# Will this change to a Trainium2 kernel pass its check?

The kernel runs 3 model parts in a row (aimv2, helium, llama1b) on the 8 cores of one Trainium2 chip. It is written with Tile and Bass and kept as a source tree under src/, which a build step joins into one file. The check builds it, runs it in the instruction-level simulator with the race detector on, and compares the outputs with a reference. The source before the change passes.

## The change

~~~diff
--- a/src/common/arena.py
+++ b/src/common/arena.py
@@ -24,7 +24,7 @@
     fold=(2, 6, 2, 2), out=(2, 3, 3, 3),
 )
 HELIUM = SimpleNamespace(
-    norm=(1, 0), raw=((6, 7), (6, 7), (4, 5)), swapped=(4, 5, 7), scores=((6, 7), (6, 7), (4, 5)), weights=(0, 1), project=(2, 5, 7),
+    norm=(1, 0), raw=((6, 7), (6, 7), (4, 5)), swapped=(3, 5, 7), scores=((6, 7), (6, 7), (4, 5)), weights=(0, 1), project=(2, 5, 7),
 )
 LLAMA1B = SimpleNamespace(chain=3, qkv=2, past=2, values=2, keys=(6, 2, 6, 2))
 class Arena:
--- a/src/schedule.py
+++ b/src/schedule.py
@@ -80,9 +80,9 @@
         (multiply, a, 1), (warm, 7, 2), (turn, a, 1), (down, a, 1, dve, act), (send_down, a, 1),
         (sq, a, 2, dve), (up, a, 2, 0), (h_weights.twice, b), (sums, a, 2), (roots, a, 2), scale(dve, 0, 0, range(4)), (halve, a, 2), (activate, a, 2),
         (up, a, 2, 1), (sq, a, 3, act), scale(dve, 0, 0, range(4, 8)), (multiply, a, 2), (h_weights.angles, b, (4, 5)), (warm, 2, 3), (turn, a, 2),
-        scale(dve, 0, 1, range(8)), scale(act, 1, 0, range(8)), (warm, 2, 4),
+        scale(dve, 0, 1, range(8)), scale(act, 1, 0, range(8)), (warm, 2, 6),
         (a_fold.run, a, 1), (a_fold.send, a, 1), (h_weights.add_up, b, 0), scale(dve, 1, 1, range(8)), (project, a, 0), (down, a, 2, act, act), (send_down, a, 2),
-        (up, a, 3, 0), (sums, a, 3), (roots, a, 3), (h_weights.add_up, b, 1), (halve, a, 3), (activate, a, 3), (up, a, 3, 1, range(4)), (send_x1, a, 0),
+        (up, a, 3, 0), (sums, a, 3), (roots, a, 3), (h_weights.add_up, b, 1), (halve, a, 3), (up, a, 3, 1, range(4)), (send_x1, a, 0),
     ]
 def helium(k, a, b, c):
     act, dve = k.act, k.dve
@@ -93,29 +93,28 @@
     mix = lambda t: [(h_att.mix, b, t, 0), (h_att.mix, b, t, 1), (h_att.send, b, t, 0), (h_att.send, b, t, 1)]
     return [
         (sq, a, b, 0, act), (h_loads.load_back, b, [a.zR[0]]), (l_loads.load_queries, c, [a.zR[0]]),
-        (products, a, b, 0, 0), (rounded, b, 0, 0), (sums, b, 0), (roots, b, 0), (products, a, b, 0, 1), (swap, b, 0, 0), (products, a, b, 0, 2), (rounded, b, 0, 1), (rotate, b, 0, 0),
+        (products, a, b, 0, 0), (rounded, b, 0, 0), (sums, b, 0), (roots, b, 0), (a_up.activate, a, 3), (products, a, b, 0, 1), (swap, b, 0, 0), (products, a, b, 0, 2), (rounded, b, 0, 1), (rotate, b, 0, 0),
         (up, a, 3, 1, range(4, 6)), (swap, b, 0, 1), (values, b, 0), (spread, b, 0), (up, a, 3, 1, range(6, 8)), (table, b, 0), (rotate, b, 0, 1), (warm, 4, 2),
-        (scores, b, 0, 0), (scores, b, 0, 1), (exponents, b, 0, 0), (exponents, b, 0, 1), (fold, a, 2), (a_fold.turn_rows, a, 1, 3), (warm, 4, 2),
-        (divide, b, 0, 0), (divide, b, 0, 1), (weights, b, 0, 0, dve), (weights, b, 0, 1, act), (a_up.multiply, a, 3), (warm, 4, 1), (h_att.mix, b, 0, 0), (h_att.mix, b, 0, 1), (send_z, a, 2), (h_att.send, b, 0, 0), (h_att.send, b, 0, 1), (a_fold.copy_rows, a, 1, dve, 3), (turn, a, 3), (warm, 6, 2),
+        (scores, b, 0, 0), (scores, b, 0, 1), (exponents, b, 0, 0), (exponents, b, 0, 1), (a_fold.turn_rows, a, 1, 3), (warm, 4, 3),
+        (divide, b, 0, 0), (divide, b, 0, 1), (weights, b, 0, 0, dve), (weights, b, 0, 1, act), (a_up.multiply, a, 3), (warm, 4, 1), *mix(0), (fold, a, 2), (a_fold.copy_rows, a, 1, dve, 3), (send_z, a, 2), (turn, a, 3), (warm, 6, 2),
         (down, a, 3, dve, act), (a_up.squares, a, 0, act), (up, a, 0, 0), (a_up.sums, a, 0), (a_up.roots, a, 0), (a_up.halve, a, 0), (a_up.activate, a, 0),
         (send_down, a, 3),
-        (h_project.run, a, b, 0), (l_loads.load_front, c, [b.mixb[0]]), (l_enter.send, b, c), (l_qkv.tables, c, 4),
+        (h_project.run_first, a, b, 0), (warm, 3, 4), (h_project.run_heads, b, 0, (0, 1)), (l_loads.load_front, c, [b.mixb[0]]), (l_enter.send, b, c), (l_qkv.tables, c, 4),
         (sq, a, b, 1, dve), (products, a, b, 1, 0), (rounded, b, 1, 0), (sums, b, 1), (roots, b, 1),
         (products, a, b, 1, 1), (swap, b, 1, 0), (products, a, b, 1, 2), (rounded, b, 1, 1), (rotate, b, 1, 0), (swap, b, 1, 1), (values, b, 1),
-        (spread, b, 1), (table, b, 1), (rotate, b, 1, 1), (fold, a, 3), (send_z, a, 3),
-        (scores, b, 1, 0), (scores, b, 1, 1), (warm, 2, 1),
-        (exponents, b, 1, 0), (exponents, b, 1, 1),
-        (l_loads.load_cache, c, "k", [0, 1], [c.xR, a.ys[3]]), (l_loads.load_cache, c, "v", [0, 1], [c.xR]), (l_loads.load_back, c, [c.xR]), (l_enter.turn, c), (a_fold.turn_rows, a, 2, 1), (l_enter.gain, c), (a_fold.copy_rows, a, 2, act, 1),
-        (l_qkv.products, c, 0), (l_enter.sums, c), (divide, b, 1, 0), (divide, b, 1, 1), (l_enter.roots, c), (l_qkv.scale_tables, c), (l_qkv.products, c, 1),
+        (spread, b, 1), (table, b, 1), (rotate, b, 1, 1),
+        (l_loads.load_cache, c, "k", [0, 1], [c.xR, a.ys[3]]), (l_loads.load_cache, c, "v", [0, 1], [c.xR]), (l_loads.load_back, c, [c.xR]),
+        (warm, 2, 1), (l_enter.turn, c), (l_enter.gain, c), (fold, a, 3), (send_z, a, 3), (scores, b, 1, 0), (scores, b, 1, 1), (l_qkv.products, c, 0), (l_enter.sums, c), (exponents, b, 1, 0), (exponents, b, 1, 1), (l_enter.roots, c),
+        (a_fold.turn_rows, a, 2, 1), (l_qkv.scale_tables, c), (a_fold.copy_rows, a, 2, act, 1), (divide, b, 1, 0), (divide, b, 1, 1), (l_qkv.products, c, 1),
         (l_qkv.rotate, c), (weights, b, 1, 0, act), (weights, b, 1, 1, act), (up, a, 0, 1),
         (sq, a, b, 2, dve), (products, a, b, 2, 0), (rounded, b, 2, 0), (a_up.multiply, a, 0), *mix(1), (warm, 7, 2), keys[0], (turn, a, 0), (products, a, b, 2, 1), (sums, b, 2), (roots, b, 2),
         (swap, b, 2, 0), (rotate, b, 2, 0), (l_scores.spread, c), (products, a, b, 2, 2), (rounded, b, 2, 1), keys[1], (swap, b, 2, 1), (values, b, 2), (spread, b, 2), (table, b, 2),
         (rotate, b, 2, 1), keys[2], keys[3], (outputs.send_y1, b, 0), (outputs.store_y0, a, 1, 2), (a_fold.turn_rows, a, 3, 0), (scores, b, 2, 0), (scores, b, 2, 1), (l_scores.scores, c), (a_fold.copy_rows, a, 3, act, 0),
         (exponents, b, 2, 0), (l_scores.exponents, c), (exponents, b, 2, 1), (a_down.products, a, 0), (a_down.copy, a, 0, act, act), (warm, 2, 1), (divide, b, 2, 0), (l_scores.divide, c), (divide, b, 2, 1), (l_mix.turn, c),
         (weights, b, 2, 0, act), (weights, b, 2, 1, dve), (l_mix.values, c), (h_att.mix, b, 2, 0), (h_att.mix, b, 2, 1), (l_mix.lift, c),
-        (h_att.send, b, 2, 0), (h_att.send, b, 2, 1), (l_mix.send, c), (send_down, a, 0), (outputs.store_y1, 0), (outputs.store_y0, a, 3),
-        (h_project.run, a, b, 1), (outputs.send_y1, b, 1), (h_project.run_first, a, b, 2), (h_project.run_heads, b, 2, (0, 1)), (outputs.send_y1, b, 2),
-        (fold, a, 0), (l_project.run_first, b, c), (a_fold.rows, a, 0), (l_project.run_rest, b, c), (outputs.send_y0, a), (outputs.send_y2, c),
+        (send_down, a, 0), (h_att.send, b, 2, 0), (h_att.send, b, 2, 1), (l_mix.send, c), (outputs.store_y1, 0), (outputs.store_y0, a, 3),
+        (h_project.run, a, b, 1), (outputs.send_y1, b, 1), (fold, a, 0), (h_project.run_first, a, b, 2), (a_fold.rows, a, 0), (h_project.run_heads, b, 2, (0, 1)), (outputs.send_y0, a), (outputs.send_y1, b, 2),
+        (l_project.run_first, b, c), (l_project.run_rest, b, c), (outputs.send_y2, c),
         (outputs.close,), (outputs.store_last, a, b, c),
     ]
 
~~~

## Review

The change moves HELIUM.swapped[0] from 4 to 3, takes activate of tile 3 out of the aimv2 list and reorders the helium list. What does src/common/arena.py say about how these numbers place tiles?

~~~text
$ cat -n src/common/arena.py | sed -n '1,80p'
1	from types import SimpleNamespace
2	from src.common.types import BF16, F32, P
3	SLAB = 207 * 1024
4	BANKS = 8
5	K = 1024
6	ENTRY, ENTRY_KEYS, ENTRY_END = 0, 16 * K, 24 * K
7	WEIGHTS1, WEIGHTS1_END = 24 * K, 49 * K
8	WORK1, WORK1_END = 49 * K, 88 * K
9	SOFTMAX1 = WORK1
10	HEADS1 = WORK1 + 8 * K
11	HIDDEN1, HIDDEN1_END = WORK1 + 12 * K, WORK1 + 12 * K + 7040
12	DOWN1 = WORK1_END - 11 * K
13	WEIGHTS2, WEIGHTS2_END = 88 * K, 112 * K
14	TWIN2, TWIN2_END = WEIGHTS2 + 8 * K, WEIGHTS2 + 16 * K
15	WORK2, WORK2_END = 112 * K, 132 * K
16	CONSTS, CONSTS_END = 132 * K, 136 * K
17	RECEIVE, RECEIVE_END = 136 * K, 205 * K
18	GAINS, GAINS_END = 205 * K, 206 * K
19	assert GAINS_END <= SLAB
20	AIMV2 = SimpleNamespace(
21	    rows=(0, 1, 2, 3), q=4, k=5, v=6, table=7,
22	    scores=(0, 1, 2, 3), weights=(4, 7), mix=(5, 6), project=(7, 1, 2, 3),
23	    gate=(4, 4, 6, 4), up=(5, 5, 7, 5), hidden=(0, 1), third=(3, 4, 6, 4), down=((6, 7), (2, 3), (2, 3), (2, 3)),
24	    fold=(2, 6, 2, 2), out=(2, 3, 3, 3),
25	)
26	HELIUM = SimpleNamespace(
27	    norm=(1, 0), raw=((6, 7), (6, 7), (4, 5)), swapped=(4, 5, 7), scores=((6, 7), (6, 7), (4, 5)), weights=(0, 1), project=(2, 5, 7),
28	)
29	LLAMA1B = SimpleNamespace(chain=3, qkv=2, past=2, values=2, keys=(6, 2, 6, 2))
30	class Arena:
31	    def __init__(self, nc, stack):
32	        self.nc = nc
33	        self.slab = stack.enter_context(nc.sbuf_tensor("slab", [P, SLAB // 2], BF16))
34	        self.base = nc.sbuf_base - SLAB
35	        self.bank = [stack.enter_context(nc.psum_tensor(f"bank{i}", [P, 512], F32)) for i in range(BANKS)]
36	        self.used = {}
37	    def place(self, name, shape, dtype, at, end=SLAB):
38	        size = 2 if dtype == BF16 else 4
39	        for n in shape[1:]:
40	            size *= n
41	        assert at % 64 == 0 and at + size <= end, (name, at, size, end)
42	        tensor = self.nc.alloc_sbuf_tensor_at(name, list(shape), dtype, offset=self.base + at)
43	        self.used[name] = (at, at + size)
44	        return tensor, -(-(at + size) // 64) * 64
45	    def lay(self, places, at, end, prefix=""):
46	        out = {}
47	        for name, (shape, dtype) in places.items():
48	            out[name], at = self.place(prefix + name, shape, dtype, at, end)
49	        return out, at
50	def wide(bank):
51	    return bank.bitcast(BF16)
~~~

The arena hands out raw PSUM banks by number, with swapped indexed per tile (probably t) and gate, up and down by tile. Which order of steps does src/schedule.py give before the change, and how are steps bound to functions?

~~~text
$ cat -n src/schedule.py | sed -n '1,80p'
1	from contextlib import ExitStack
2	from src import outputs
3	from src.aimv2 import attention as a_att
4	from src.aimv2 import fold as a_fold
5	from src.aimv2 import loads as a_loads
6	from src.aimv2 import mlp_down as a_down
7	from src.aimv2 import mlp_up as a_up
8	from src.aimv2 import norm as a_norm
9	from src.aimv2 import plan as a_plan
10	from src.aimv2 import project as a_project
11	from src.aimv2 import qkv as a_qkv
12	from src.common import arena, consts, exchange, gains
13	from src.common.core import Core
14	from src.common.play import CUT, play
15	from src.common.warm import warm
16	from src.helium import attention as h_att
17	from src.helium import loads as h_loads
18	from src.helium import norm as h_norm
19	from src.helium import plan as h_plan
20	from src.helium import project as h_project
21	from src.helium import qkv as h_qkv
22	from src.helium import weights as h_weights
23	from src.llama1b import cache as l_cache
24	from src.llama1b import enter as l_enter
25	from src.llama1b import loads as l_loads
26	from src.llama1b import mix as l_mix
27	from src.llama1b import plan as l_plan
28	from src.llama1b import project as l_project
29	from src.llama1b import qkv as l_qkv
30	from src.llama1b import scores as l_scores
31	def run(tc, ins, outs):
32	    with ExitStack() as stack:
33	        k = Core(tc, ins, outs, stack)
34	        a = a_plan.Plan(k.arena)
35	        b = h_plan.Plan(k.arena, a.receive_end)
36	        c = l_plan.Plan(k.arena, b.work_end, b.receive_end)
37	        k.gains = gains.Gains(k.arena, k.consts.end, arena.CONSTS_END)
38	        k.gathered = outputs.Gathered(k.nc, outs)
39	        buffers = [x[:] for x in a.received + b.received + c.received] + [x[:, :] for x in k.gathered.received]
40	        with exchange.opened(tc, buffers, 32) as k.exchange, tc.manual_schedule():
41	            play(k, "enter", enter(k, a, b, c))
42	            play(k, "aimv2", aimv2(k, a, b, c))
43	            play(k, "helium", helium(k, a, b, c))
44	def enter(k, a, b, c):
45	    dve = k.dve
46	    turn, copy, squares = a_norm.turn, a_norm.copy, a_norm.squares
47	    return [
48	        (a_loads.load_entry, a),
49	        (consts.first,), (warm, 7, 3), CUT,
50	        (consts.rest,), (h_weights.constants, b), CUT,
51	        (a_loads.load_mlp, a), (a_loads.load_own, a), (h_project.load_own, b), (l_loads.load_angles, c),
52	        (warm, 7, 4), (turn, a, 0), (copy, a, 0, dve), (squares, a, 0), (warm, 6, 2), (turn, a, 1), (copy, a, 1, dve), (squares, a, 1), (warm, 6, 2),
53	        (turn, a, 2), (copy, a, 2, dve), (squares, a, 2), (warm, 6, 2), (turn, a, 3), (copy, a, 3, dve), (squares, a, 3), CUT,
54	        (gains.turn, 7), (warm, 6, 5), CUT,
55	        (a_norm.roots, a),
56	    ]
57	def aimv2(k, a, b, c):
58	    act, dve = k.act, k.dve
59	    scores, exponents, copy, mix, send_mix = a_att.scores, a_att.exponents, a_att.copy, a_att.mix, a_att.send
60	    divide, weights = a_att.divide, a_att.weights
61	    project, send_x1 = a_project.run, a_project.send
62	    gain = lambda lane, w, tiles: (a_up.gains, a, lane, w, tiles)
63	    scale = lambda lane, half, part, tiles: (h_weights.scale, b, lane, half, part, tiles)
64	    sq, up, sums, roots = a_up.squares, a_up.products, a_up.sums, a_up.roots
65	    halve, activate, multiply, turn, down, send_down = a_up.halve, a_up.activate, a_up.multiply, a_up.turn, a_down.run, a_down.send
66	    queries, keys, values = a_qkv.copy_queries, a_qkv.copy_keys, a_qkv.copy_values
67	    return [
68	        (a_qkv.gains_qk, a), (a_qkv.gains_v, a), (a_norm.diagonals, a), (a_qkv.products_qk, a),
69	        (a_qkv.products_v, a, range(6)), (queries, a, 1, 1), (keys, a), (queries, a, 2, 2),
70	        (scores, a, 1), (a_qkv.products_v, a, (6, 7)), (scores, a, 2), (scores, a, 3), (exponents, a, 1), (values, a),
71	        (queries, a, 0, 1), (scores, a, 0), (exponents, a, 2),
72	        (warm, 4, 2), (divide, a, 1), (weights, a, 1), (exponents, a, 3), (warm, 5, 2), (copy, a, 1, dve), (mix, a, 1), (send_mix, a, 1),
73	        (divide, a, 2), (weights, a, 2), (warm, 6, 1), (copy, a, 2, act), (exponents, a, 0), (mix, a, 2), (send_mix, a, 2),
74	        (divide, a, 3), (weights, a, 3), (warm, 5, 2), (copy, a, 3, dve), (mix, a, 3), (send_mix, a, 3),
75	        (divide, a, 0), gain(dve, a.wg, range(8)), gain(act, a.wu, range(4)), (warm, 4, 3),
76	        (project, a, 1), (send_x1, a, 1), (weights, a, 0), (copy, a, 0, act), (warm, 5, 4), (mix, a, 0), (send_mix, a, 0), (warm, 7, 2),
77	        (project, a, 2), (send_x1, a, 2), (warm, 7, 3), (project, a, 3), (send_x1, a, 3),
78	        (h_loads.load_front, b, [a.mixR[2]]), (h_loads.load_rest, b, [a.mixR[2]]), gain(act, a.wu, range(4, 8)), (gains.widen,), (warm, 7, 4),
79	        (sq, a, 1, dve), (up, a, 1, 0, range(4)), (sums, a, 1), (roots, a, 1), (up, a, 1, 0, range(4, 8)), (halve, a, 1), (activate, a, 1), (up, a, 1, 1),
80	        (multiply, a, 1), (warm, 7, 2), (turn, a, 1), (down, a, 1, dve, act), (send_down, a, 1),
~~~

The arena tables show swapped of tile 0 and gate of tile 3 both on bank 4 before the change. How do the helpers of src/aimv2/mlp_up.py order their accesses?

~~~text
$ cat -n src/aimv2/mlp_up.py | sed -n '1,71p'
1	from src.aimv2.config import EPS, GAIN_M, HID, HIDDEN, KT, STAT, turn_of
2	from src.common import norms
3	from src.common.arena import AIMV2, wide
4	from src.common.types import ACT, ALU, P
5	GATE, UP, TURN = AIMV2.gate, AIMV2.up, AIMV2.hidden
6	def gains(k, p, lane, w, tiles):
7	    for i in tiles:
8	        g = k.consts.gains1[:, GAIN_M + i : GAIN_M + i + 1]
9	        if lane is k.act:
10	            n = lane.add(k.nc.scalar.activation(w[:, i, :], w[:, i, :], ACT.Copy, scale=g))
11	        else:
12	            n = lane.add(lane.engine.tensor_scalar(w[:, i, :], w[:, i, :], g, None, ALU.mult))
13	        p.at["gained", id(w), i] = n
14	    lane.over(w)
15	def squares(k, p, t, lane):
16	    p.at["squared", t] = norms.square(k, lane, p.sq[t][:], p.x1R[t][:])
17	    lane.over(p.x1R[t], p.sq[t])
18	def products(k, p, t, part, tiles=range(KT)):
19	    nc, (number, w) = k.nc, ((GATE[t], p.wg), (UP[t], p.wu))[part]
20	    bank = k.bank[number]
21	    if tiles[0] == 0:
22	        k.take(k.pe, number)
23	    for j in tiles:
24	        k.pe.wait(p.at.get(("gained", id(w), j)))
25	        inst = nc.tensor.matmul(bank[:, 0:HIDDEN], p.x1R[t][:, j, :], w[:, j, :], start=j == 0, stop=j == KT - 1)
26	    p.at["multiplied", t, part] = k.pe.add(inst)
27	    k.pe.over(p.x1R[t], w, bank)
28	def sums(k, p, t):
29	    p.at["summed", t] = norms.sums(k, TURN[turn_of(t) % 2], p.sq[t], STAT, p.at["squared", t])
30	def roots(k, p, t):
31	    p.at["rooted", t] = norms.root(k, TURN[turn_of(t) % 2], p.mean[t], p.rh[t], 4 * EPS, p.at["summed", t])
32	def halve(k, p, t):
33	    k.dve.wait(p.at["rooted", t])
34	    p.at["halved", t] = k.dve.add(k.nc.vector.scalar_tensor_tensor(p.c[t][:], p.rh[t][:], 2.0, p.rh[t][:], ALU.mult, ALU.mult))
35	    k.dve.over(p.rh[t], p.c[t])
36	def activate(k, p, t):
37	    nc, i = k.nc, turn_of(t) % 2
38	    gate = k.bank[GATE[t]]
39	    k.take(k.act, ("tanh", i))
40	    k.act.wait(p.at["multiplied", t, 0], p.at["rooted", t])
41	    n = k.act.add(nc.scalar.activation(p.tanh[i][:], gate[:, 0:HIDDEN], ACT.Tanh, scale=p.rh[t][:]))
42	    k.act.over(p.rh[t])
43	    k.take(k.dve, ("gate", i))
44	    k.dve.wait(n)
45	    n = k.dve.add(nc.vector.scalar_tensor_tensor(p.gate[i][:], p.tanh[i][:], 1.0, gate[:, 0:HIDDEN], ALU.add, ALU.mult))
46	    p.at["gated", t] = k.give(n, GATE[t], ("tanh", i))
47	    k.dve.over(gate, p.tanh[i], p.gate[i])
48	def multiply(k, p, t):
49	    nc, i = k.nc, turn_of(t) % 2
50	    up = k.bank[UP[t]]
51	    k.take(k.dve, ("hid", i))
52	    k.dve.wait(p.at["multiplied", t, 1], p.at["gated", t], p.at["halved", t])
53	    for j, (first, w) in enumerate(HID):
54	        cols = slice(first, first + w)
55	        n = k.dve.add(nc.vector.scalar_tensor_tensor(p.hid[i][:, cols], up[:, cols], p.c[t][:], p.gate[i][:, cols], ALU.mult, ALU.mult))
56	        p.at["hidden", t, j] = n
57	    k.give(n, UP[t], ("gate", i))
58	    k.dve.over(up, p.gate[i], p.c[t], p.hid[i])
59	def turn(k, p, t):
60	    nc, i = k.nc, turn_of(t) % 2
61	    for j, (first, w) in enumerate(HID):
62	        number = (TURN[i], TURN[1 - i], AIMV2.third[t])[j]
63	        out = wide(k.bank[number])[0:w, 0:P]
64	        k.take(k.pe, number)
65	        k.pe.wait(p.at["hidden", t, j])
66	        n = k.pe.add(nc.tensor.transpose(out, p.hid[i][:, first : first + w], k.consts.ident[:]))
67	        k.act.wait(n)
68	        p.at["turned", t, j] = k.give(k.act.add(nc.scalar.copy(p.hidT[t][0:w, j, :], out)), number)
69	        k.act.over(k.bank[number], p.hidT[t])
70	    k.give(n, ("hid", i))
71	    k.pe.over(p.hid[i])
~~~

These helpers call wait, add and over on the lanes k.act, k.dve and k.pe. What do they do in src/common/lanes.py?

~~~text
$ cat -n src/common/lanes.py | sed -n '1,54p'
1	from contextlib import contextmanager
2	from dataclasses import dataclass
3	@dataclass(frozen=True)
4	class Mark:
5	    lane: "Lane"
6	    section: int
7	    n: int
8	def flat(marks):
9	    for m in marks:
10	        if isinstance(m, tuple):
11	            yield from flat(m)
12	        elif m is not None:
13	            yield m
14	class Lane:
15	    def __init__(self, tc, engine, name):
16	        self.engine, self.sem = engine, tc.alloc_semaphore(name)
17	        self.n, self.section, self.done = 0, 0, None
18	    def begin(self, section, done):
19	        self.n, self.section, self.done = 0, section, done
20	    def add(self, inst):
21	        inst.then_inc(self.sem, 1)
22	        self.n += 1
23	        return Mark(self, self.section, self.n)
24	    def wait(self, *marks):
25	        last = {}
26	        for m in flat(marks):
27	            if m.section == self.section and m.n > last.get(m.lane.sem.num, m).n - 1:
28	                last[m.lane.sem.num] = m
29	        for m in last.values():
30	            self.engine.wait_ge(m.lane.sem, m.n)
31	    def over(self, *tensors):
32	        self.done.setdefault((self.sem, self.n), []).extend(t[:] for t in tensors)
33	class Lanes:
34	    def __init__(self, tc):
35	        nc = tc.nc
36	        self.tc, self.sections = tc, 0
37	        self.touched = {}
38	        self.pe = Lane(tc, nc.tensor, "pe")
39	        self.act = Lane(tc, nc.scalar, "act")
40	        self.dve = Lane(tc, nc.vector, "dve")
41	        self.pool = Lane(tc, nc.gpsimd, "pool")
42	        self.all = (self.pe, self.act, self.dve, self.pool)
43	    @contextmanager
44	    def section(self, name):
45	        self.sections += 1
46	        self.touched.clear()
47	        done = {}
48	        for lane in self.all:
49	            lane.begin(self.sections, done)
50	        with self.tc.tile_critical(name=name, done=done):
51	            yield
52	            for lane in self.all:
53	                if lane.n:
54	                    lane.over(*self.touched.values())
~~~

In mlp_up.py, products and turn call k.take before their first write to a bank. What does src/common/core.py do in take?

~~~text
$ cat -n src/common/core.py | sed -n '1,28p'
1	from src.common.arena import Arena
2	from src.common.consts import Consts
3	from src.common.lanes import Lanes
4	from src.common.stream import Stream
5	class Core(Lanes):
6	    def __init__(self, tc, ins, outs, stack):
7	        super().__init__(tc)
8	        self.nc, self.ins, self.outs = tc.nc, ins, outs
9	        self.arena = Arena(tc.nc, stack)
10	        self.bank = self.arena.bank
11	        self.consts = Consts(self.arena, self.touched)
12	        self.stream = Stream(tc)
13	        self.exchange = None
14	        self.held, self.busy = {}, set()
15	    def take(self, lane, *names):
16	        self.wait_for(lane, *names)
17	        for name in names:
18	            if isinstance(name, int):
19	                assert name not in self.busy, f"bank {name} is still in use"
20	                self.busy.add(name)
21	    def wait_for(self, lane, *names):
22	        assert not self.busy & set(names), f"of banks {names} one is still in use"
23	        lane.wait(*(self.held.get(name) for name in names))
24	    def give(self, mark, *names):
25	        for name in names:
26	            self.held[name] = mark
27	            self.busy.discard(name)
28	        return mark
~~~

HELIUM.swapped is used by the helium qkv steps. How does src/helium/qkv.py use the swapped and raw banks?

~~~text
$ cat -n src/helium/qkv.py | sed -n '1,69p'
1	from src.common import matmul
2	from src.common.arena import HELIUM
3	from src.common.types import ACT, ALU, P
4	from src.helium.config import HEADS, KT, z_tile
5	from src.helium.weights import key_or_value, queries
6	RAW, SWAPPED = HELIUM.raw, HELIUM.swapped
7	Q = HEADS * P
8	def products(k, a, b, t, part):
9	    nc, (first, second) = k.nc, RAW[t]
10	    received, z = z_tile(a, t)
11	    if part < 2:
12	        k.take(k.pe, RAW[t][part])
13	    k.pe.wait(*(b.at.get(("added", min(part, 1), j)) for j in range(KT)))
14	    if part == 0:
15	        for h in range(HEADS):
16	            cols = slice(h * P, (h + 1) * P)
17	            inst = matmul.accumulate(nc, k.bank[first][:, cols], [(queries(b, j, h), z[:, j, :]) for j in range(KT)])
18	    elif part == 1:
19	        inst = matmul.accumulate(nc, k.bank[second][:, P : 2 * P], [(z[:, j, :], key_or_value(b, j, 1)) for j in range(KT)])
20	    else:
21	        inst = matmul.accumulate(nc, k.bank[second][:, 0:P], [(key_or_value(b, j, 0), z[:, j, :]) for j in range(KT)])
22	    b.at["multiplied", t, part] = k.pe.add(inst)
23	    k.pe.over(received, (b.wq, b.wkv)[part > 0], k.bank[RAW[t][part > 0]])
24	def rounded(k, b, t, part):
25	    bank, cols = k.bank[RAW[t][part]], slice(part * Q, part * Q + (Q, P)[part])
26	    if part == 0:
27	        k.take(k.act, ("qkb", t % 2))
28	    k.act.wait(b.at["multiplied", t, 2 * part])
29	    b.at["rounded", t, part] = k.act.add(k.nc.scalar.copy(b.qkb[t % 2][:, cols], bank[:, 0 : (Q, P)[part]]))
30	    k.act.over(bank, b.qkb[t % 2])
31	def swap(k, b, t, part):
32	    number, cols, n = (SWAPPED[t], RAW[t][0])[part], slice(part * Q, part * Q + (Q, P)[part]), (Q, P)[part]
33	    k.take(k.pe, number)
34	    k.pe.wait(b.at["rounded", t, part])
35	    mark = k.pe.add(k.nc.tensor.matmul(k.bank[number][:, 0:n], k.consts.swap[:], b.qkb[t % 2][:, cols], start=True, stop=True))
36	    b.at["swapped", t, part] = k.give(mark, ("qkb", t % 2))
37	    k.pe.over(b.qkb[t % 2], k.bank[number])
38	def values(k, b, t):
39	    bank = k.bank[RAW[t][1]]
40	    k.act.wait(b.at["multiplied", t, 2], b.at["rooted", t])
41	    b.at["scaled", t] = k.act.add(k.nc.scalar.activation(b.v[:, t, :], bank[:, P : 2 * P], ACT.Copy, scale=b.r[t][:]))
42	    k.act.over(bank, b.v, b.r[t])
43	def rotate(k, b, t, part):
44	    nc, dve, n = k.nc, k.dve, (HEADS, 1)[part]
45	    tokens, slots = slice(t * P, (t + 1) * P), slice(part * HEADS, part * HEADS + n)
46	    raw, swapped = RAW[t][part], (SWAPPED[t], RAW[t][0])[part]
47	    heads = lambda number: k.bank[number][:, 0 : n * P].rearrange("p (h c) -> p h c", h=n)
48	    table = lambda i: b.angles[:, i, tokens].unsqueeze(1).to_broadcast([P, n, P])
49	    k.take(dve, ("turned", part), "angles")
50	    dve.wait(b.at["rounded", t, part], b.at["scaled", t] if part else None)
51	    mark = dve.add(nc.vector.tensor_tensor(b.turnA[:, slots, :], heads(raw), table(0), ALU.mult))
52	    k.give(mark, raw)
53	    dve.over(k.bank[raw])
54	    dve.wait(b.at["swapped", t, part])
55	    mark = dve.add(nc.vector.tensor_tensor(b.turnB[:, slots, :], heads(swapped), table(1), ALU.mult))
56	    b.at["half turned", t, part] = k.give(mark, swapped)
57	    dve.over(k.bank[swapped], b.angles)
58	    dve.wait(mark)
59	    if part == 0:
60	        mark = dve.add(nc.vector.tensor_tensor(b.qkT[:, slots, tokens], b.turnA[:, slots, :], b.turnB[:, slots, :], ALU.add))
61	    else:
62	        mark = dve.add(nc.vector.tensor_tensor(b.turnK[:], b.turnA[:, HEADS, :], b.turnB[:, HEADS, :], ALU.add))
63	        dve.wait(mark, b.at["tabled", t])
64	        number = HELIUM.norm[t % 2]
65	        mark = dve.add(nc.vector.tensor_tensor(b.qkT[:, HEADS, tokens], b.turnK[:], k.bank[number][:, 0:P], ALU.mult))
66	        k.give(mark, number)
67	        dve.over(b.turnK, k.bank[number])
68	    b.at["rotated", t] = k.give(mark, ("turned", part))
69	    dve.over(b.qkT, b.turnA, b.turnB)
~~~

Folds of tiles 2, 3 and 0 move in the schedule. How does src/aimv2/fold.py order its bank, exchange and copies?

~~~text
$ cat -n src/aimv2/fold.py | sed -n '1,44p'
1	from src.aimv2.config import KT
2	from src.common import matmul
3	from src.common.arena import AIMV2, wide
4	from src.common.types import ALU, CORES, P
5	def run(k, p, t):
6	    nc, number, bank = k.nc, AIMV2.fold[t], k.bank[AIMV2.fold[t]]
7	    out = bank[:, 0:P]
8	    k.take(k.pe, number)
9	    n = k.pe.add(matmul.accumulate(nc, out, [(k.consts.ident[:], p.dnR[t][:, r, :]) for r in range(CORES)]))
10	    k.pe.over(p.dnR[t])
11	    k.dve.wait(n)
12	    p.at["folded", t] = n = k.dve.add(nc.vector.tensor_tensor(p.ys[t][:], out, p.x1f[t][:], ALU.add))
13	    k.give(n, number)
14	    k.dve.over(bank, p.x1f[t], p.ys[t])
15	def send(k, p, t):
16	    k.exchange.gather(p.zR[t - 1][:], p.ys[t][:], "R (i j) c -> S (R i) j c", j=KT)
17	def turn_rows(k, p, t, number):
18	    out = wide(k.bank[number])[:].rearrange("p (j c) -> p j c", j=KT)
19	    k.take(k.pe, number)
20	    for j in range(KT):
21	        inst = k.nc.tensor.transpose(out[:, j, :], p.zR[t - 1][:, j, :], k.consts.ident[:])
22	    p.at["rows", t] = k.pe.add(inst)
23	    k.pe.over(p.zR[t - 1], k.bank[number])
24	def copy_rows(k, p, t, lane, number):
25	    nc, bank = k.nc, k.bank[number]
26	    columns = wide(bank)[:].rearrange("p (j c) -> p c j", j=KT)
27	    out = p.yN[t - 1][:].rearrange("p r c -> p (r c)").rearrange("p (c j) -> p c j", j=KT)
28	    lane.wait(p.at["rows", t])
29	    inst = nc.scalar.copy(out, columns) if lane is k.act else nc.vector.tensor_copy(out, columns)
30	    k.give(lane.add(inst), number)
31	    lane.over(bank, p.yN[t - 1])
32	def all_rows(k, p, t, lane, number):
33	    turn_rows(k, p, t, number)
34	    copy_rows(k, p, t, lane, number)
35	def rows(k, p, t):
36	    nc, number, bank = k.nc, AIMV2.out[t], k.bank[AIMV2.out[t]]
37	    out = wide(bank)[:, 0:P]
38	    k.take(k.pe, number)
39	    k.pe.wait(p.at["folded", t])
40	    n = k.pe.add(nc.tensor.transpose(out, p.ys[t][:], k.consts.ident[:]))
41	    k.pe.over(p.ys[t])
42	    k.act.wait(n)
43	    k.give(k.act.add(nc.scalar.copy(p.yn[:], out)), number)
44	    k.act.over(bank, p.yn)
~~~

The reads showed static busy checks in take and lane waits only on marks of one section. Open hazard: load_cache now precedes fold of tile 3 although it names a.ys[3]. How does src/common/stream.py use the list of guards given to a load?

~~~text
$ cat -n src/common/stream.py | sed -n '1,21p'
1	RING = 12
2	class Stream:
3	    def __init__(self, tc):
4	        self.tc, self.nc = tc, tc.nc
5	        self.ring = [tc.alloc_semaphore(f"load{i}") for i in range(RING)]
6	        self.next = 0
7	    def load(self, name, loads, queue="sync", after=(), cap=None):
8	        done, count, engine = {}, {}, getattr(self.nc, queue)
9	        with self.tc.tile_critical(name=name, done=done):
10	            if after:
11	                engine.keepalive_nop([engine.lower_ap(t[:]) for t in after])
12	                done[self.ring[self.next % RING], 16] = [t[:] for t in after]
13	            for tensor, dst, src in loads:
14	                i = self.next % RING
15	                self.next += 1
16	                count[i] = count.get(i, 0) + 16
17	                engine.dma_start(dst, src, **({"max_dma_last_dim": cap} if cap else {})).then_inc(self.ring[i], 16)
18	                done.setdefault((self.ring[i], count[i]), []).append(tensor[:])
19	def pieces(tensor, dst, src, step):
20	    n = dst.shape[1]
21	    return [(tensor, dst[:, i : min(i + step, n)], src[:, i : min(i + step, n)]) for i in range(0, n, step)]
~~~

l_enter.turn and l_enter.gain are moved ahead of fold 3 and the scores of helium tile 1. Which banks, lanes and tiles do the steps of src/llama1b/enter.py use?

~~~text
$ cat -n src/llama1b/enter.py | sed -n '1,44p'
1	from src.common import consts, norms
2	from src.common.arena import LLAMA1B, wide
3	from src.common.types import ALU, P
4	from src.llama1b.config import EPS, GAIN, KT, SEQS, STAT
5	BANK = LLAMA1B.chain
6	def send(k, b, c):
7	    k.exchange.gather(c.xR[:], b.ys[0][1 : 2 * SEQS : 2, :], "R b c -> S b R c")
8	def turn(k, c):
9	    bank = k.bank[BANK]
10	    k.take(k.pe, BANK)
11	    columns = c.xR[:].rearrange("b r c -> b (r c)").rearrange("b (p u) -> b u p", u=KT)
12	    for u in range(KT):
13	        inst = k.nc.tensor.transpose(wide(bank)[:, u * SEQS : (u + 1) * SEQS], columns[:, u, :], k.consts.ident[0:SEQS, 0:SEQS])
14	    c.at["turned"] = k.pe.add(inst)
15	    k.pe.over(c.xR)
16	def gain(k, c):
17	    bank = k.bank[BANK]
18	    x = wide(bank)[:, 0 : KT * SEQS].rearrange("p (u b) -> p u b", u=KT)
19	    columns = k.consts.gains2[:, GAIN : GAIN + KT].unsqueeze(2).to_broadcast([P, KT, SEQS])
20	    k.take(k.dve, "llama tables")
21	    k.dve.wait(c.at["turned"])
22	    gained = c.at["gained"] = k.dve.add(k.nc.vector.tensor_tensor(c.xg[:, :, 0:SEQS], x, columns, ALU.mult))
23	    k.dve.over(bank, c.xg)
24	    k.act.wait(gained)
25	    c.at["squared"] = k.give(norms.square(k, k.act, c.sq[:], x), BANK)
26	    k.act.over(bank, c.sq)
27	def sums(k, c):
28	    bank = k.bank[BANK]
29	    k.take(k.pe, BANK)
30	    k.pe.wait(c.at["squared"])
31	    squares = c.sq[:].rearrange("p j b -> p (j b)")
32	    c.at["summed"] = k.pe.add(k.nc.tensor.matmul(bank[:, 0 : KT * SEQS], k.consts.ones[:], squares, start=True, stop=True))
33	    k.pe.over(c.sq, bank)
34	def roots(k, c):
35	    bank = k.bank[BANK]
36	    own = k.consts.means[:].unsqueeze(1).to_broadcast([P, KT, SEQS])
37	    k.dve.wait(c.at["summed"])
38	    squares = bank[:, 0 : KT * SEQS].rearrange("p (j b) -> p j b", j=KT)
39	    n = k.dve.add(k.nc.vector.scalar_tensor_tensor(c.sq[:], squares, EPS / KT / consts.STAT[STAT], own, ALU.add, ALU.mult, accum_out=c.mean[:]))
40	    k.give(n, BANK)
41	    k.dve.over(bank, c.sq)
42	    k.pool.wait(n)
43	    c.at["rooted"] = k.pool.add(norms.inverse_root(k, c.r[:], c.mean[:]))
44	    k.pool.over(c.mean, c.r)
~~~

The qkv steps of llama1b now interleave with exponents of helium tile 1. What do the functions of src/llama1b/qkv.py wait on and which bank do they hold?

~~~text
$ cat -n src/llama1b/qkv.py | sed -n '1,54p'
1	from src.common.arena import LLAMA1B
2	from src.common.types import ACT, ALU, P
3	from src.llama1b.config import COLUMNS, GROUP, GROUPS, HEAD, HEADS, KT
4	BANK = LLAMA1B.qkv
5	N = HEADS + 1
6	def tables(k, c, number):
7	    nc, g, pool, act, bank = k.nc, k.nc.gpsimd, k.pool, k.act, k.bank[number]
8	    k.take(k.pe, number)
9	    row = c.angles[:].rearrange("o i e -> o (i e)")
10	    n = k.pe.add(nc.tensor.matmul(bank[:, 0:64], k.consts.ones[0:1, :], row, start=True, stop=True))
11	    k.pe.over(c.angles, bank)
12	    act.wait(n)
13	    cos, sin = (bank[:, 32 * i : 32 * (i + 1)] for i in range(2))
14	    act.add(nc.scalar.copy(c.trig[:, 0, :, :], cos.unsqueeze(1).to_broadcast([P, 2, 32])))
15	    for i, sign in enumerate((-1.0, 1.0)):
16	        n = act.add(nc.scalar.activation(c.trig[:, 1, i, :], sin, ACT.Copy, scale=sign))
17	    c.at["trig"] = k.give(n, number)
18	    act.over(c.trig, bank)
19	    pool.add(g.memset(c.ownT[:], 0.0))
20	    pool.add(g.memset(c.xg[:], 0.0))
21	    k.give(pool.add(g.memset(c.spread[:], 0.0)), "llama tables")
22	    pool.over(c.spread, c.ownT, c.xg)
23	def scale_tables(k, c):
24	    k.act.wait(c.at["rooted"], c.at["trig"])
25	    c.at["trigr"] = k.act.add(k.nc.scalar.activation(c.trigr[:], c.trig[:], ACT.Copy, scale=c.r[:]))
26	    k.act.over(c.r, c.trig, c.trigr)
27	def products(k, c, part):
28	    nc, bank, q = k.nc, k.bank[BANK], HEADS * HEAD
29	    if part == 0:
30	        k.take(k.pe, BANK)
31	        k.pe.wait(c.at["gained"])
32	    for first in range(part * KT // 2, (part + 1) * KT // 2, GROUPS):
33	        for cols, weights in ((slice(0, q), lambda i: c.wq[:, i, :]), (slice(q, COLUMNS), lambda i: c.wkv[:, :, i, :])):
34	            for g in range(GROUPS):
35	                i, rows = first + g, slice(g * GROUP, (g + 1) * GROUP)
36	                one = dict(start=i == g and cols.start == 0, stop=i >= KT - GROUPS and cols.start == q)
37	                inst = nc.tensor.matmul(bank[rows, cols], c.xg[:, i, :], weights(i), **one)
38	    c.at["multiplied"] = k.pe.add(inst)
39	    k.pe.over(c.xg, c.wq, c.wkv, bank)
40	def rotate(k, c):
41	    nc, dve, bank = k.nc, k.dve, k.bank[BANK]
42	    heads = bank[:, 0 : N * HEAD].rearrange("b (h s e) -> b h s e", h=N, s=2)
43	    cos = c.trigr[:, 0, :, :].unsqueeze(1).to_broadcast([P, N, 2, 32])
44	    turnA, turnB = (x[:].rearrange("b h (s e) -> b h s e", s=2) for x in (c.turnA, c.turnB))
45	    dve.wait(c.at["multiplied"], c.at["trigr"])
46	    dve.add(nc.vector.tensor_tensor(turnA, heads, cos, ALU.mult))
47	    for s in range(2):
48	        sin = c.trigr[:, 1, s, :].unsqueeze(1).to_broadcast([P, N, 32])
49	        n = dve.add(nc.vector.tensor_tensor(turnB[:, :, s, :], heads[:, :, 1 - s, :], sin, ALU.mult))
50	    dve.wait(n)
51	    c.at["rotated"] = dve.add(nc.vector.tensor_tensor(c.turned[:], c.turnA[:], c.turnB[:], ALU.add))
52	    n = dve.add(nc.vector.tensor_scalar(c.vparts[:], bank[:, N * HEAD : COLUMNS], c.r[:], None, ALU.mult))
53	    c.at["vparts"] = k.give(n, BANK)
54	    dve.over(k.bank[BANK], c.r, c.trigr, c.vparts, c.turnA, c.turnB, c.turned)
~~~

Open: the cache load names a.ys[3] through keepalive_nop before fold of tile 3 writes it. Do the pages of docs describe keepalive_nop, tile_critical or uninitialized reads?

~~~text
$ grep -rnE 'keepalive|[Uu]ninit|unwritten|tile_critical' docs
(library or docs, not printed)
~~~

The docs grep pointed to 02-tile.md lines 118 to 170. What does it say about waits at entry, done and an operand that nothing has written?

~~~text
$ cat -n docs/trainium-docs/programming-models/02-tile.md | sed -n '114,174p'
(library or docs, not printed)
~~~

Whether a keepalive_nop operand must be written stays open. With the lines printed above and the bank accounting, does the changed kernel pass?

## Verdict

1. The change delays activate of aimv2 tile 3, moves HELIUM.swapped[0] from bank 4 to 3, moves folds, sends and cache loads, and splits h_project.run for tile 0.
2. Banks: gate[3] is 4 and stays busy until activate gives it (mlp_up.py 46). Swap of tile 0 takes bank 3, rotate gives it (qkv.py 56), and turn_rows takes it afterwards with a PE wait (fold.py 19), so core.py 19 does not fire. Copy_rows gives it before down of tile 3, which uses (2, 3).
3. Fold 3 gives bank 2 (fold.py 13) before l_qkv.products takes it; gain gives bank 3 (enter.py 25) before sums. Marks of older sections are dropped (lanes.py 27), but over lists xg, sq and the banks.
4. In the tail fold 0 gives bank 2 before rows takes it, while the projects use 5, 7 and 3.
5. The heaviest risk is open: load_cache names a.ys[3] before fold 3 writes it. The NOP likely moves no data and likely is not checked as a read, so a pass is the likelier outcome.

Forecast: passes.

## The check

~~~text
tile_stack_aimv2_helium_llama1b.py: 45 modules, 1757 lines
Relative error of output 0 in the simulator: 3.684e-03
Relative error of output 1 in the simulator: 6.046e-03
Relative error of output 2 in the simulator: 7.658e-03
1 passed
~~~

## What the pass rests on

The check passed with three output errors below 1e-2, so the forecast of a pass held, though the treatment of the NOP operand stays unexplained. The choice tried here is the place of activate of aimv2 tile 3 in the helium list. Does the build refuse the kernel when activate comes after (warm, 4, 2), with swapped[0] left at 3?

HELIUM.swapped[0] = 3 keeps the swap of helium tile 0 off bank 4. Since the change, the gate product of aimv2 tile 3 stays in bank 4 until activate runs in the helium list, and (swap, b, 0, 0) comes after activate in the list. Activate gives bank 4 before swap, so bank 4 is free by then, and with swapped[0] = 4 the take of the swap would add the wait for the DVE mark. Bank 3 thus likely serves speed. The choice that guards is the place of activate before (warm, 4, 2); without it, the busy check in core.py line 22 should stop the build.

~~~diff
--- a/src/schedule.py
+++ b/src/schedule.py
@@ -93,8 +93,8 @@
     mix = lambda t: [(h_att.mix, b, t, 0), (h_att.mix, b, t, 1), (h_att.send, b, t, 0), (h_att.send, b, t, 1)]
     return [
         (sq, a, b, 0, act), (h_loads.load_back, b, [a.zR[0]]), (l_loads.load_queries, c, [a.zR[0]]),
-        (products, a, b, 0, 0), (rounded, b, 0, 0), (sums, b, 0), (roots, b, 0), (a_up.activate, a, 3), (products, a, b, 0, 1), (swap, b, 0, 0), (products, a, b, 0, 2), (rounded, b, 0, 1), (rotate, b, 0, 0),
-        (up, a, 3, 1, range(4, 6)), (swap, b, 0, 1), (values, b, 0), (spread, b, 0), (up, a, 3, 1, range(6, 8)), (table, b, 0), (rotate, b, 0, 1), (warm, 4, 2),
+        (products, a, b, 0, 0), (rounded, b, 0, 0), (sums, b, 0), (roots, b, 0), (products, a, b, 0, 1), (swap, b, 0, 0), (products, a, b, 0, 2), (rounded, b, 0, 1), (rotate, b, 0, 0),
+        (up, a, 3, 1, range(4, 6)), (swap, b, 0, 1), (values, b, 0), (spread, b, 0), (up, a, 3, 1, range(6, 8)), (table, b, 0), (rotate, b, 0, 1), (warm, 4, 2), (a_up.activate, a, 3),
         (scores, b, 0, 0), (scores, b, 0, 1), (exponents, b, 0, 0), (exponents, b, 0, 1), (a_fold.turn_rows, a, 1, 3), (warm, 4, 3),
         (divide, b, 0, 0), (divide, b, 0, 1), (weights, b, 0, 0, dve), (weights, b, 0, 1, act), (a_up.multiply, a, 3), (warm, 4, 1), *mix(0), (fold, a, 2), (a_fold.copy_rows, a, 1, dve, 3), (send_z, a, 2), (turn, a, 3), (warm, 6, 2),
         (down, a, 3, dve, act), (a_up.squares, a, 0, act), (up, a, 0, 0), (a_up.sums, a, 0), (a_up.roots, a, 0), (a_up.halve, a, 0), (a_up.activate, a, 0),
~~~

Likely refused at the build: warm on bank 4 likely calls wait_for while the gate product still holds the bank, so an AssertionError should say that of banks (4,) one is still in use; no core should run.

~~~text
tile_stack_aimv2_helium_llama1b.py: 45 modules, 1757 lines
src/main.py:14: in tile_stack_aimv2_helium_llama1b_kernel
src/schedule.py:43: in schedule__run
src/common/play.py:17: in common_play__play
src/common/play.py:10: in flush
src/common/warm.py:3: in common_warm__warm
src/common/core.py:22: in wait_for
    assert not self.busy & set(names), f"of banks {names} one is still in use"
E   AssertionError: of banks (4, 'blank') one is still in use
1 failed
~~~

## Why

In the changed src/schedule.py, bank 4 holds the gate product of aimv2 tile 3 from (up, a, 3, 0) until a_up.activate gives it back, now in the helium list. That step still precedes (warm, 4, 2), so the busy check in src/common/core.py finds the bank free. With activate put after that warm and swapped[0] still 3, the build stopped in wait_for: bank 4 was still in use. No run isolated whether the swap needs bank 3, what the moved folds, sends and cache loads do, or why naming a.ys[3] before fold 3 writes it did no harm; the changed kernel passed with all of them. In these runs, the kernel held with activate of aimv2 tile 3 before the first helium warm on bank 4, and the build failed with it right after that warm.

Read before the verdict: src/common/arena.py:1-80, src/schedule.py:1-80, src/aimv2/mlp_up.py:1-71, src/common/lanes.py:1-54, src/common/core.py:1-28, src/helium/qkv.py:1-69, src/aimv2/fold.py:1-44, src/common/stream.py:1-21, src/llama1b/enter.py:1-44, src/llama1b/qkv.py:1-54, docs/trainium-docs/programming-models/02-tile.md:114-174.
